# Will this change to a Trainium2 kernel pass its check?

The kernel runs 3 model parts in a row (aimv2, helium, llama1b) on the 8 cores of one Trainium2 chip. It is written with Tile and Bass and kept as a source tree under src/, which a build step joins into one file. The check builds it, runs it in the instruction-level simulator with the race detector on, and compares the outputs with a reference. The source before the change passes.

## The change

~~~diff
--- a/src/common/arena.py
+++ b/src/common/arena.py
@@ -20,12 +20,12 @@
     rows=(0, 1, 2, 3), q=4, k=5, v=6, table=7,
     scores=(0, 1, 2, 3), weights=(4, 7), mix=(5, 6), project=(7, 1, 2, 3),
     gate=(4, 4, 6, 4), up=(5, 5, 7, 5), hidden=(0, 1), down=((6, 7), (2, 3), (2, 3), (2, 3)),
-    fold=(2, 6, 2, 2), out=(2, 3, 0, 3),
+    fold=(2, 6, 2, 0), out=(2, 3, 0, 3),
 )
 HELIUM = SimpleNamespace(
     norm=(1, 0), raw=(6, 6, 4), swapped=(7, 7, 5), scores=((6, 7), (6, 7), (4, 5)), weights=(0, 1), project=(2, 6, 7),
 )
-LLAMA1B = SimpleNamespace(chain=3, qkv=2, past=2, values=2, keys=(4, 5))
+LLAMA1B = SimpleNamespace(chain=3, qkv=2, past=2, values=2, keys=(2, 3, 4, 5))
 class Arena:
     def __init__(self, nc, stack):
         self.nc = nc
--- a/src/helium/loads.py
+++ b/src/helium/loads.py
@@ -8,11 +8,13 @@
         src = k.ins[f"helium_w_{name}"][first : first + 1024, :].rearrange("(k p) c -> p k c", p=P)
         loads.append((w, w[:, :, c : c + n], src))
     return loads
-def load_angles(k, b, after):
+def load_angles(k, b):
     loads = [(raw, raw[:], k.ins[name][:, :].rearrange("(t p) c -> p t c", p=P)) for raw, name in ((b.cosn, "helium_cos"), (b.sinn, "helium_sin"))]
-    k.stream.load("load_angles", loads, after=after)
+    k.stream.load("load_angles", loads)
 def load_front(k, b, after):
-    k.stream.load("load_helium", rows(k, b, 0) + rows(k, b, 1), after=after)
+    low, high = rows(k, b, 0), rows(k, b, 1)
+    k.stream.load("load_helium", low[:1] + high, after=after)
+    k.stream.load("load_helium_kv", low[1:], queue="scalar", after=after)
 def load_back(k, b, after):
     src = k.ins["helium_w_o"][:, :].rearrange("(k p) c -> p k c", p=P)
     k.stream.load("load_helium_o", pieces(b.wo, b.wo[:], src, 8), after=after)
--- a/src/llama1b/cache.py
+++ b/src/llama1b/cache.py
@@ -19,5 +19,5 @@
     lane.over(bank, c.keysT)
 def steps(k, c):
     act, dve = (k.act, k.nc.scalar.copy), (k.dve, k.nc.vector.tensor_copy)
-    return [(turn, c, 2 * i, BANKS[i % 2], *(act, dve)[i % 2]) for i in range(4)]
+    return [(turn, c, 2 * i, BANKS[i], *(act, dve)[i % 2]) for i in range(4)]
 
--- a/src/llama1b/scores.py
+++ b/src/llama1b/scores.py
@@ -42,7 +42,7 @@
         nc.tensor.matmul(new[0:ROWS, 0:SEQS], c.spread[:, j * ROWS : (j + 1) * ROWS], c.knew[:], start=j == 0, stop=False)
     c.at["scored new"] = pe.add(nc.tensor.matmul(new[0:ROWS, 0:SEQS], ident[0:ROWS, 0:ROWS], k.consts.own_key[:], start=False, stop=True))
     pe.over(c.spread, c.knew, c.keysT, past, new)
-def weights(k, c):
+def exponents(k, c):
     nc, act, dve = k.nc, k.act, k.dve
     past, new = k.bank[PASTS], k.bank[NEW]
     dve.wait(c.at["scored"])
@@ -54,9 +54,11 @@
     act.wait(n)
     act.add(softmax.exponents(nc, c.weights[:, 0:PAST], past[0:ROWS, :], c.nmax[:, 2:3], c.rsum[:, 0:1]))
     n = act.add(softmax.exponents(nc, c.weights[:, PAST:], new[0:ROWS, 0:SEQS], c.nmax[:, 2:3], c.rsum[:, 1:2]))
-    k.give(n, PASTS, NEW)
+    c.at["powered"] = k.give(n, PASTS, NEW)
     act.over(past, new, c.nmax)
-    dve.wait(n)
+def divide(k, c):
+    nc, dve = k.nc, k.dve
+    dve.wait(c.at["powered"])
     n = dve.add(nc.vector.tensor_tensor(c.rsum[:, 2:3], c.rsum[:, 0:1], c.rsum[:, 1:2], ALU.add))
     dve.wait(n)
     c.at["weighed"] = softmax.divide(k, c.weights[:], c.rsum[:, 2:3], c.rinv[:])
--- a/src/schedule.py
+++ b/src/schedule.py
@@ -45,11 +45,11 @@
     return [
         (a_loads.load_entry, a),
         (consts.first,), CUT,
-        (a_loads.load_index,), (a_loads.load_mlp, a),
+        (a_loads.load_index,), (a_loads.load_mlp, a), (h_loads.load_angles, b),
         (warm, 7, 4), (turn, a, 0), (copy, a, 0, dve), (squares, a, 0), (warm, 7, 3), CUT,
         (gains.turn, 7, 1), CUT,
         (turn, a, 1), (copy, a, 1, dve), (squares, a, 1), (turn, a, 2), (copy, a, 2, dve), (squares, a, 2),
-        (turn, a, 3), (copy, a, 3, dve), (squares, a, 3), (warm, 7, 1), (a_norm.roots, a),
+        (turn, a, 3), (copy, a, 3, dve), (squares, a, 3), (warm, 7, 1), (a_norm.roots, a), (l_loads.load_cache, c, "k", [0], []),
         (a_loads.load_own, a),
         (consts.rest,), (h_weights.constants, b), CUT,
     ]
@@ -74,7 +74,7 @@
         (project, a, 1), (send_x1, a, 1), gain(dve, a.wg, range(3)), (mix, a, 0),
         (project, a, 2), (send_x1, a, 2), (send_mix, a, 0), gain(dve, a.wg, range(3, 8)), gain(act, a.wu, range(2)),
         (project, a, 3), (send_x1, a, 3), gain(dve, a.wu, range(4, 8)), gain(act, a.wu, range(2, 4)), (warm, 4, 6),
-        (sq, a, 1, dve), (h_loads.load_angles, b, [a.x1R[1]]), (h_loads.load_front, b, [a.x1R[1]]),
+        (sq, a, 1, dve), (h_loads.load_front, b, [a.x1R[1]]),
         (up, a, 1, 0), (sums, a, 1), (roots, a, 1), (up, a, 1, 1), (activate, a, 1),
         (up, a, 2, 0), (sq, a, 2, dve), (turn, a, 1), (h_weights.twice, b), (sums, a, 2), (roots, a, 2), (warm, 2, 1),
         (down, a, 1, dve, act), (send_down, a, 1),
@@ -91,26 +91,28 @@
     swap, values, table, rotate, own = h_qkv.swap, h_qkv.values, h_norm.table, h_qkv.rotate, h_project.own_columns
     mix = lambda t: [(h_att.mix, b, t, 0), (h_att.mix, b, t, 1), (h_att.send, b, t)]
     return [
-        (sq, a, b, 0, act), (h_loads.load_back, b, [a.zR[0]]), (l_loads.load_queries, c, [a.zR[0]]), (l_loads.load_cache, c, "k", [0], [a.zR[0]]),
+        (sq, a, b, 0, act), (h_loads.load_back, b, [a.zR[0]]), (l_loads.load_queries, c, [a.zR[0]]),
         (products, a, b, 0, 0), (sums, b, 0), (roots, b, 0), (products, a, b, 0, 1), (rounded, b, 0), (values, b, 0), (swap, b, 0), (table, b, 0),
         (turn, a, 3), (rotate, b, 0), (own, a, b, 0), (warm, 4, 3),
         (scores, b, 0, 0), (scores, b, 0, 1), (fold, a, 2), (send_z, a, 2), (warm, 4, 3), (divide, b, 0, 0), (weights, b, 0, 0, dve), (warm, 4, 1),
         (divide, b, 0, 1), (weights, b, 0, 1, dve), (warm, 4, 1), *mix(0),
-        (down, a, 3, dve, act), (send_down, a, 3), (a_up.squares, a, 0, act), (up, a, 0, 0), (a_up.sums, a, 0), (a_up.roots, a, 0), (a_fold.rows, a, 1),
+        (down, a, 3, dve, act), (send_down, a, 3), (a_up.squares, a, 0, act), (up, a, 0, 0), (a_fold.rows, a, 1),
         (sq, a, b, 1, dve), (products, a, b, 1, 0), (sums, b, 1), (roots, b, 1), (products, a, b, 1, 1), (rounded, b, 1), (values, b, 1),
+        (a_up.sums, a, 0), (a_up.roots, a, 0),
         (h_project.run, b, 0), (l_loads.load_front, c, [b.mixR[0]]), (l_loads.load_cache, c, "k", [1], [b.mixR[0]]),
-        (swap, b, 1), (l_enter.pick, b, c), (l_enter.send, c), (table, b, 1), (rotate, b, 1), (own, a, b, 1), (fold, a, 3), (send_z, a, 3),
-        (up, a, 0, 1), (a_up.activate, a, 0), keys[0], (scores, b, 1, 0), (scores, b, 1, 1), (a_fold.rows, a, 2), (a_fold.rows, a, 3),
-        (turn, a, 0), (divide, b, 1, 0), (divide, b, 1, 1), keys[1], (warm, 3, 2),
+        (swap, b, 1), (l_enter.pick, b, c), (l_enter.send, c), (table, b, 1), (rotate, b, 1), (own, a, b, 1),
+        (scores, b, 1, 0), (scores, b, 1, 1), keys[0], (fold, a, 3), (send_z, a, 3), keys[1], (up, a, 0, 1), (a_fold.rows, a, 2),
         (l_enter.gain, c), (l_loads.load_cache, c, "v", [0, 1], [c.xR]), (l_loads.load_back, c, [c.xR]),
-        (l_qkv.products, c, 0), (l_enter.sums, c), (l_enter.roots, c), (l_qkv.tables, c), (l_qkv.scale_tables, c), (l_qkv.products, c, 1),
-        (l_qkv.rotate, c), (weights, b, 1, 0, act), (weights, b, 1, 1, act), keys[2], keys[3], *mix(1), (outputs.send_first, a, b), (outputs.store_first, a, b),
-        (l_scores.spread, c), (warm, 2, 2), (l_scores.scores, c), (sq, a, b, 2, dve), (l_scores.weights, c),
-        (products, a, b, 2, 0), (sums, b, 2), (products, a, b, 2, 1), (rounded, b, 2), (l_mix.turn, c), (roots, b, 2), (values, b, 2), (swap, b, 2),
-        (l_mix.values, c), (table, b, 2), (rotate, b, 2), (own, a, b, 2), (warm, 6, 1), (l_mix.lift, c), (l_mix.send, c),
+        (divide, b, 1, 0), (divide, b, 1, 1), (l_qkv.products, c, 0), (l_enter.sums, c), (l_enter.roots, c), (a_up.activate, a, 0),
+        (l_qkv.tables, c), (l_qkv.scale_tables, c), (l_qkv.products, c, 1),
+        (l_qkv.rotate, c), (weights, b, 1, 0, act), (weights, b, 1, 1, act), keys[2], keys[3],
+        (l_scores.spread, c), *mix(1), (outputs.send_first, a, b), (turn, a, 0), (a_fold.rows, a, 3), (l_scores.scores, c), (sq, a, b, 2, dve),
+        (l_scores.exponents, c), (products, a, b, 2, 0), (sums, b, 2), (roots, b, 2), (products, a, b, 2, 1), (l_scores.divide, c), (rounded, b, 2),
+        (l_mix.turn, c), (table, b, 2), (swap, b, 2), (values, b, 2),
+        (l_mix.values, c), (rotate, b, 2), (own, a, b, 2), (warm, 6, 2), (l_mix.lift, c), (l_mix.send, c),
         (scores, b, 2, 0), (scores, b, 2, 1), (down, a, 0, dve, act), (send_down, a, 0), (divide, b, 2, 0), (divide, b, 2, 1),
-        (weights, b, 2, 0, dve), (weights, b, 2, 1, act), *mix(2), (l_project.run, b, c), (h_project.run, b, 1), (fold, a, 0), (a_fold.rows, a, 0),
-        (warm, 3, 6), (h_project.run, b, 2),
+        (weights, b, 2, 0, dve), (weights, b, 2, 1, act), *mix(2), (outputs.store_first, a, b), (l_project.run, b, c), (h_project.run, b, 1), (fold, a, 0),
+        (a_fold.rows, a, 0), (warm, 3, 2), (h_project.run, b, 2),
         (outputs.send_last, a, b, c), (outputs.store_last, a, b, c),
     ]
 
~~~

## Review

The diff reorders src/schedule.py around lines 45-115, drops the waits of load_angles and of the first load_cache, and changes arena slots fold and keys. Which steps stand before and after the moved loads, folds and turns in the source before the change?

~~~text
$ cat -n src/schedule.py | sed -n '40,118p'
40	            play(k, "aimv2", aimv2(k, a, b, c))
41	            play(k, "helium", helium(k, a, b, c))
42	def enter(k, a, b, c):
43	    dve = k.dve
44	    turn, copy, squares = a_norm.turn, a_norm.copy, a_norm.squares
45	    return [
46	        (a_loads.load_entry, a),
47	        (consts.first,), CUT,
48	        (a_loads.load_index,), (a_loads.load_mlp, a),
49	        (warm, 7, 4), (turn, a, 0), (copy, a, 0, dve), (squares, a, 0), (warm, 7, 3), CUT,
50	        (gains.turn, 7, 1), CUT,
51	        (turn, a, 1), (copy, a, 1, dve), (squares, a, 1), (turn, a, 2), (copy, a, 2, dve), (squares, a, 2),
52	        (turn, a, 3), (copy, a, 3, dve), (squares, a, 3), (warm, 7, 1), (a_norm.roots, a),
53	        (a_loads.load_own, a),
54	        (consts.rest,), (h_weights.constants, b), CUT,
55	    ]
56	def aimv2(k, a, b, c):
57	    act, dve = k.act, k.dve
58	    scores, exponents, weights, copy, mix, send_mix = a_att.scores, a_att.exponents, a_att.weights, a_att.copy, a_att.mix, a_att.send
59	    project, send_x1 = a_project.run, a_project.send
60	    gain = lambda lane, w, tiles: (a_up.gains, a, lane, w, tiles)
61	    scale = lambda lane, half, tiles: (h_weights.scale, b, lane, half, tiles)
62	    sq, up, sums, roots = a_up.squares, a_up.products, a_up.sums, a_up.roots
63	    activate, turn, down, send_down = a_up.activate, a_up.turn, a_down.run, a_down.send
64	    queries, keys, values = a_qkv.copy_queries, a_qkv.copy_keys, a_qkv.copy_values
65	    return [
66	        (a_qkv.gains_qk, a), (a_qkv.gains_v, a), (a_norm.diagonals, a), (a_qkv.products_qk, a),
67	        (a_qkv.products_v, a, range(6)), (queries, a, 1, 1), (keys, a), (queries, a, 2, 2),
68	        (scores, a, 1), (a_qkv.products_v, a, (6, 7)), (scores, a, 2), (scores, a, 3), (exponents, a, 1), (values, a),
69	        (queries, a, 0, 1), (scores, a, 0), (exponents, a, 2),
70	        (warm, 4, 2), (weights, a, 1), (exponents, a, 3), (warm, 5, 2), (copy, a, 1, dve), (mix, a, 1), (send_mix, a, 1),
71	        (weights, a, 2), (warm, 6, 1), (copy, a, 2, act), (exponents, a, 0), (mix, a, 2), (send_mix, a, 2),
72	        (weights, a, 3), (warm, 5, 2), (copy, a, 3, dve), (mix, a, 3), (send_mix, a, 3),
73	        (gains.turn, 4, 2), (weights, a, 0), (warm, 6, 1), (copy, a, 0, act), (warm, 4, 3),
74	        (project, a, 1), (send_x1, a, 1), gain(dve, a.wg, range(3)), (mix, a, 0),
75	        (project, a, 2), (send_x1, a, 2), (send_mix, a, 0), gain(dve, a.wg, range(3, 8)), gain(act, a.wu, range(2)),
76	        (project, a, 3), (send_x1, a, 3), gain(dve, a.wu, range(4, 8)), gain(act, a.wu, range(2, 4)), (warm, 4, 6),
77	        (sq, a, 1, dve), (h_loads.load_angles, b, [a.x1R[1]]), (h_loads.load_front, b, [a.x1R[1]]),
78	        (up, a, 1, 0), (sums, a, 1), (roots, a, 1), (up, a, 1, 1), (activate, a, 1),
79	        (up, a, 2, 0), (sq, a, 2, dve), (turn, a, 1), (h_weights.twice, b), (sums, a, 2), (roots, a, 2), (warm, 2, 1),
80	        (down, a, 1, dve, act), (send_down, a, 1),
81	        (up, a, 2, 1), scale(dve, 0, range(5)), (activate, a, 2), (sq, a, 3, act), (up, a, 3, 0), scale(dve, 0, (5, 6, 7)),
82	        (sums, a, 3), (roots, a, 3), (turn, a, 2), scale(act, 1, (0,)), (project, a, 0), scale(dve, 1, (5, 6, 7)), (warm, 2, 3),
83	        (a_fold.run, a, 1), (a_fold.send, a, 1), (send_x1, a, 0), scale(act, 1, (1, 2, 3)), (down, a, 2, act, act), (send_down, a, 2), scale(act, 1, (4,)),
84	        (h_weights.add_up, b, (0, 1, 2, 3, 5, 6, 7, 4)), (up, a, 3, 1), (h_weights.angles, b, (7, 6)), (activate, a, 3), (warm, 7, 1),
85	    ]
86	def helium(k, a, b, c):
87	    act, dve = k.act, k.dve
88	    scores, divide, weights, keys = h_att.scores, h_att.divide, h_att.weights, l_cache.steps(k, c)
89	    up, turn, down, send_down, fold, send_z = a_up.products, a_up.turn, a_down.run, a_down.send, a_fold.run, a_fold.send
90	    sq, products, sums, roots, rounded = h_norm.squares, h_qkv.products, h_norm.sums, h_norm.roots, h_qkv.rounded
91	    swap, values, table, rotate, own = h_qkv.swap, h_qkv.values, h_norm.table, h_qkv.rotate, h_project.own_columns
92	    mix = lambda t: [(h_att.mix, b, t, 0), (h_att.mix, b, t, 1), (h_att.send, b, t)]
93	    return [
94	        (sq, a, b, 0, act), (h_loads.load_back, b, [a.zR[0]]), (l_loads.load_queries, c, [a.zR[0]]), (l_loads.load_cache, c, "k", [0], [a.zR[0]]),
95	        (products, a, b, 0, 0), (sums, b, 0), (roots, b, 0), (products, a, b, 0, 1), (rounded, b, 0), (values, b, 0), (swap, b, 0), (table, b, 0),
96	        (turn, a, 3), (rotate, b, 0), (own, a, b, 0), (warm, 4, 3),
97	        (scores, b, 0, 0), (scores, b, 0, 1), (fold, a, 2), (send_z, a, 2), (warm, 4, 3), (divide, b, 0, 0), (weights, b, 0, 0, dve), (warm, 4, 1),
98	        (divide, b, 0, 1), (weights, b, 0, 1, dve), (warm, 4, 1), *mix(0),
99	        (down, a, 3, dve, act), (send_down, a, 3), (a_up.squares, a, 0, act), (up, a, 0, 0), (a_up.sums, a, 0), (a_up.roots, a, 0), (a_fold.rows, a, 1),
100	        (sq, a, b, 1, dve), (products, a, b, 1, 0), (sums, b, 1), (roots, b, 1), (products, a, b, 1, 1), (rounded, b, 1), (values, b, 1),
101	        (h_project.run, b, 0), (l_loads.load_front, c, [b.mixR[0]]), (l_loads.load_cache, c, "k", [1], [b.mixR[0]]),
102	        (swap, b, 1), (l_enter.pick, b, c), (l_enter.send, c), (table, b, 1), (rotate, b, 1), (own, a, b, 1), (fold, a, 3), (send_z, a, 3),
103	        (up, a, 0, 1), (a_up.activate, a, 0), keys[0], (scores, b, 1, 0), (scores, b, 1, 1), (a_fold.rows, a, 2), (a_fold.rows, a, 3),
104	        (turn, a, 0), (divide, b, 1, 0), (divide, b, 1, 1), keys[1], (warm, 3, 2),
105	        (l_enter.gain, c), (l_loads.load_cache, c, "v", [0, 1], [c.xR]), (l_loads.load_back, c, [c.xR]),
106	        (l_qkv.products, c, 0), (l_enter.sums, c), (l_enter.roots, c), (l_qkv.tables, c), (l_qkv.scale_tables, c), (l_qkv.products, c, 1),
107	        (l_qkv.rotate, c), (weights, b, 1, 0, act), (weights, b, 1, 1, act), keys[2], keys[3], *mix(1), (outputs.send_first, a, b), (outputs.store_first, a, b),
108	        (l_scores.spread, c), (warm, 2, 2), (l_scores.scores, c), (sq, a, b, 2, dve), (l_scores.weights, c),
109	        (products, a, b, 2, 0), (sums, b, 2), (products, a, b, 2, 1), (rounded, b, 2), (l_mix.turn, c), (roots, b, 2), (values, b, 2), (swap, b, 2),
110	        (l_mix.values, c), (table, b, 2), (rotate, b, 2), (own, a, b, 2), (warm, 6, 1), (l_mix.lift, c), (l_mix.send, c),
111	        (scores, b, 2, 0), (scores, b, 2, 1), (down, a, 0, dve, act), (send_down, a, 0), (divide, b, 2, 0), (divide, b, 2, 1),
112	        (weights, b, 2, 0, dve), (weights, b, 2, 1, act), *mix(2), (l_project.run, b, c), (h_project.run, b, 1), (fold, a, 0), (a_fold.rows, a, 0),
113	        (warm, 3, 6), (h_project.run, b, 2),
114	        (outputs.send_last, a, b, c), (outputs.store_last, a, b, c),
115	    ]
~~~

The lines give the old order: load_angles waited on a.x1R[1] at line 77, load_cache "k" [0] on a.zR[0] at line 94, and a_up.sums and roots for 0 stood in line 99. The diff moves slots in src/common/arena.py; how does the arena give out banks and bytes?

~~~text
$ cat -n src/common/arena.py | sed -n '1,80p'
1	from types import SimpleNamespace
2	from src.common.types import BF16, F32, P
3	SLAB = 207 * 1024
4	BANKS = 8
5	K = 1024
6	ENTRY, ENTRY_KEYS, ENTRY_END = 0, 16 * K, 24 * K
7	WEIGHTS1, WEIGHTS1_END = 24 * K, 49 * K
8	WORK1, WORK1_END = 49 * K, 88 * K
9	SOFTMAX1 = WORK1
10	HEADS1 = WORK1 + 8 * K
11	HIDDEN1, HIDDEN1_END = WORK1 + 12 * K, WORK1 + 12 * K + 7040
12	DOWN1 = WORK1_END - 11 * K
13	WEIGHTS2, WEIGHTS2_END = 88 * K, 112 * K
14	TWIN2, TWIN2_END = WEIGHTS2 + 8 * K, WEIGHTS2 + 16 * K
15	WORK2, WORK2_END = 112 * K, 132 * K
16	CONSTS, CONSTS_END = 132 * K, 136 * K
17	RECEIVE, RECEIVE_END = 136 * K, 206 * K
18	assert RECEIVE_END <= SLAB
19	AIMV2 = SimpleNamespace(
20	    rows=(0, 1, 2, 3), q=4, k=5, v=6, table=7,
21	    scores=(0, 1, 2, 3), weights=(4, 7), mix=(5, 6), project=(7, 1, 2, 3),
22	    gate=(4, 4, 6, 4), up=(5, 5, 7, 5), hidden=(0, 1), down=((6, 7), (2, 3), (2, 3), (2, 3)),
23	    fold=(2, 6, 2, 2), out=(2, 3, 0, 3),
24	)
25	HELIUM = SimpleNamespace(
26	    norm=(1, 0), raw=(6, 6, 4), swapped=(7, 7, 5), scores=((6, 7), (6, 7), (4, 5)), weights=(0, 1), project=(2, 6, 7),
27	)
28	LLAMA1B = SimpleNamespace(chain=3, qkv=2, past=2, values=2, keys=(4, 5))
29	class Arena:
30	    def __init__(self, nc, stack):
31	        self.nc = nc
32	        self.slab = stack.enter_context(nc.sbuf_tensor("slab", [P, SLAB // 2], BF16))
33	        self.base = nc.sbuf_base - SLAB
34	        self.bank = [stack.enter_context(nc.psum_tensor(f"bank{i}", [P, 512], F32)) for i in range(BANKS)]
35	        self.used = {}
36	    def place(self, name, shape, dtype, at, end=SLAB):
37	        size = 2 if dtype == BF16 else 4
38	        for n in shape[1:]:
39	            size *= n
40	        assert at % 64 == 0 and at + size <= end, (name, at, size, end)
41	        tensor = self.nc.alloc_sbuf_tensor_at(name, list(shape), dtype, offset=self.base + at)
42	        self.used[name] = (at, at + size)
43	        return tensor, -(-(at + size) // 64) * 64
44	    def lay(self, places, at, end, prefix=""):
45	        out = {}
46	        for name, (shape, dtype) in places.items():
47	            out[name], at = self.place(prefix + name, shape, dtype, at, end)
48	        return out, at
49	def wide(bank):
50	    return bank.bitcast(BF16)
~~~

The arena places tiles at fixed offsets in one slab and line 28 holds keys=(4, 5); it shows no check of overlap, and it does not show the bank users by step. From place and lay in arena.py: which lines of src/llama1b lay tiles at which offsets, and which give or take banks?

~~~text
$ grep -rnE '\.place\(|\.lay\(|[^_]LLAMA1B\.|\.(give|take|own|reclaim|free)\(|WEIGHTS[12]|WORK[12]|TWIN2|ENTRY|HEADS1|DOWN1' src/llama1b
src/llama1b/mix.py:4:BANK, MIX = LLAMA1B.chain, LLAMA1B.values
src/llama1b/mix.py:8:    k.take(pe, BANK)
src/llama1b/mix.py:17:    k.take(dve, "llama tables")
src/llama1b/mix.py:20:    c.at["weights turned"] = k.give(dve.add(nc.vector.tensor_copy(c.weightsT[:], past)), BANK)
src/llama1b/mix.py:26:    k.take(pe, MIX)
src/llama1b/mix.py:40:    c.at["mixed"] = k.give(act.add(nc.scalar.copy(c.mixq[:], src)), MIX)
src/llama1b/mix.py:45:    k.take(pe, BANK)
src/llama1b/mix.py:55:    k.give(act.add(nc.scalar.copy(c.mixs[:], bank[:, 0 : 2 * SEQS].rearrange("p (h b) -> p h b", h=2))), BANK)
src/llama1b/project.py:4:BANK = LLAMA1B.chain
src/llama1b/project.py:7:    k.take(k.pe, BANK)
src/llama1b/project.py:12:    k.give(k.act.add(nc.scalar.copy(c.ys[:], out)), BANK)
src/llama1b/plan.py:48:        self.lay(CACHE, arena.ENTRY, arena.ENTRY_END)
src/llama1b/plan.py:49:        self.lay(FRONT_A, arena.TWIN2, arena.TWIN2_END)
src/llama1b/plan.py:50:        self.lay(FRONT_B, arena.WEIGHTS1, arena.WEIGHTS1 + 6 * arena.K)
src/llama1b/plan.py:51:        self.lay(BACK, arena.RECEIVE, arena.RECEIVE + 8 * arena.K)
src/llama1b/plan.py:52:        self.lay(EARLY, work_at, arena.WORK2_END)
src/llama1b/plan.py:53:        self.lay(FRONT, arena.HIDDEN1, arena.HIDDEN1_END)
src/llama1b/plan.py:54:        self.lay(TAIL, self.receive(RECEIVE, receive_at, arena.RECEIVE_END), arena.SLAB)
src/llama1b/enter.py:5:BANK = LLAMA1B.chain
src/llama1b/enter.py:8:    k.take(k.pe, BANK)
src/llama1b/enter.py:16:    k.give(k.act.add(nc.scalar.copy(c.xs[:], bank[:, 0 : 2 * SEQS].rearrange("p (j c) -> p j c", j=2))), BANK)
src/llama1b/cache.py:4:BANKS = LLAMA1B.keys
src/llama1b/cache.py:7:    k.take(k.pe, number)
src/llama1b/cache.py:18:    c.at["keys", first] = k.give(lane.add(copy(dst, out)), number)
src/llama1b/scores.py:5:TURN, PASTS, NEW = LLAMA1B.chain, LLAMA1B.past, LLAMA1B.chain
src/llama1b/scores.py:9:    k.take(pe, TURN)
src/llama1b/scores.py:21:        k.take(lane, "llama tables")
src/llama1b/scores.py:31:    c.at["spread"] = k.give(tuple(done), TURN)
src/llama1b/scores.py:35:    k.take(pe, PASTS, NEW)
src/llama1b/scores.py:57:    k.give(n, PASTS, NEW)
src/llama1b/qkv.py:5:BANK = LLAMA1B.qkv
src/llama1b/qkv.py:14:    k.give(pool.add(g.memset(c.spread[:], 0.0)), "llama tables")
src/llama1b/qkv.py:23:        k.take(k.pe, BANK)
src/llama1b/qkv.py:43:    c.at["vnew"] = k.give(n, BANK)
~~~

The grep lists banks only for llama1b: keys banks are taken and given inside cache.py lines 7 to 18, CACHE lies at ENTRY, plan.py line 48. The users in aimv2 and helium stay open. Which key tiles and other cache tiles lie in ENTRY, at what sizes, and what lies in EARLY and FRONT?

~~~text
$ cat -n src/llama1b/plan.py | sed -n '1,72p'
1	from src.common import arena
2	from src.common.places import Places, per
3	from src.common.types import BF16, CORES, F32, P
4	from src.llama1b.config import HEAD, HEADS, KT, OUT, PAIRS, PAST, QUARTERS, ROWS, SEQS, TILES
5	CACHE = {
6	    **per(2, "kc", [P, SEQS // 2, TILES, HEAD], BF16),
7	    "vc": ([P, SEQS, TILES, HEAD], BF16),
8	    "keysT": ([P, PAIRS, PAST], BF16),
9	}
10	FRONT_A = {"wq": ([P, KT, HEADS * HEAD], BF16)}
11	FRONT_B = {"wkv": ([P, CORES, 2, 2, HEAD], BF16)}
12	BACK = {"wo": ([P, KT, OUT], BF16)}
13	EARLY = {
14	    "cosn": ([SEQS, 32], BF16),
15	    "sinn": ([SEQS, 32], BF16),
16	    "xs": ([P, 2, SEQS], BF16),
17	    "ownT": ([SEQS, QUARTERS, P], BF16),
18	    "mixq": ([P, QUARTERS, HEAD], BF16),
19	}
20	FRONT = {
21	    "trig": ([SEQS, 2, 2, 32], F32),
22	    "trigr": ([SEQS, 2, 2, 32], F32),
23	    "turnA": ([SEQS, HEADS + 1, HEAD], F32),
24	    "turnB": ([SEQS, HEADS + 1, HEAD], F32),
25	    "turned": ([SEQS, HEADS + 1, HEAD], BF16),
26	    "spread": ([P, PAIRS * (ROWS + 8)], BF16),
27	    "knew": ([P, SEQS], BF16),
28	    "vnew": ([SEQS, HEAD], BF16),
29	}
30	TAIL = {
31	    "sq": ([P, KT, SEQS], BF16),
32	    "xg": ([P, KT, SEQS], BF16),
33	    "weights": ([ROWS, PAST + SEQS], BF16),
34	    "weightsT": ([P, TILES, ROWS], BF16),
35	    "mixs": ([P, 2, SEQS], BF16),
36	    "ys": ([SEQS, OUT], BF16),
37	    "mean": ([SEQS, 1], F32),
38	    "r": ([SEQS, 1], F32),
39	    "nmax": ([ROWS, 3], F32),
40	    "rsum": ([ROWS, 3], F32),
41	    "rinv": ([ROWS, 1], F32),
42	}
43	RECEIVE = {"xR": ([P, CORES, 2, SEQS], BF16), "mixR": ([P, CORES, 2, SEQS], BF16), "yN": ([SEQS, CORES, OUT], BF16)}
44	class Plan(Places):
45	    def __init__(self, arena_, work_at, receive_at):
46	        super().__init__(arena_, "l_")
47	        self.at = {}
48	        self.lay(CACHE, arena.ENTRY, arena.ENTRY_END)
49	        self.lay(FRONT_A, arena.TWIN2, arena.TWIN2_END)
50	        self.lay(FRONT_B, arena.WEIGHTS1, arena.WEIGHTS1 + 6 * arena.K)
51	        self.lay(BACK, arena.RECEIVE, arena.RECEIVE + 8 * arena.K)
52	        self.lay(EARLY, work_at, arena.WORK2_END)
53	        self.lay(FRONT, arena.HIDDEN1, arena.HIDDEN1_END)
54	        self.lay(TAIL, self.receive(RECEIVE, receive_at, arena.RECEIVE_END), arena.SLAB)
~~~

CACHE lies at ENTRY in the order kc, vc, keysT, and FRONT lies at HIDDEN1, both shared regions by name; the lines do not show the sharers. The moves of turn(a, 0) and of load_cache touch both. What does src/aimv2/plan.py, whose path the diff's aimv2 steps share, place in ENTRY and HIDDEN1?

~~~text
$ cat -n src/aimv2/plan.py | sed -n '1,78p'
1	from src.aimv2.config import HIDDEN, KT, PARTS, STEP, TILES, TOKENS
2	from src.common import arena
3	from src.common.places import Places, per
4	from src.common.types import BF16, CORES, F32, P
5	ENTRY = {
6	    **per(TILES, "x", [P, KT * P], BF16),
7	    **per(2, "junk", [P, KT * P], BF16),
8	    "diag": ([P, 2, TILES, P], BF16),
9	    "table": ([P, TOKENS], F32),
10	}
11	TURNED = {"hT": ([P, KT, TOKENS], BF16)}
12	SQUARES = per(TILES, "sq", [P, KT, P], BF16)
13	WEIGHTS = {
14	    **per(PARTS, "w1", [P, 2, STEP, P], BF16),
15	    "w1v": ([P, KT, P], BF16),
16	    "wo": ([P, KT, P], BF16),
17	    "wg": ([P, KT, HIDDEN], BF16),
18	    "wu": ([P, KT, HIDDEN], BF16),
19	    "wd": ([P, 3, KT * P], BF16),
20	}
21	SOFTMAX = {**per(TILES, "P", [P, TOKENS], BF16), **per(TILES, "PT", [P, TILES, P], BF16)}
22	HEADS = {
23	    "qT": ([P, TOKENS], BF16),
24	    "kT": ([P, TOKENS], BF16),
25	    "v": ([P, TILES, P], BF16),
26	}
27	ROWS = {
28	    **per(2, "tanh", [P, HIDDEN], F32),
29	    **per(2, "gate", [P, HIDDEN], F32),
30	    **per(2, "hid", [P, HIDDEN], BF16),
31	}
32	WORK = {
33	    "xs": ([P, TILES, P], BF16),
34	    **per(TILES, "mixs", [P, P], BF16),
35	    **per(TILES, "x1f", [P, P], F32),
36	    **per(TILES, "x1s", [P, P], BF16),
37	    **per(TILES, "ys", [P, P], BF16),
38	    **per(TILES, "yn", [P, P], BF16),
39	    "ssq": ([P, TILES], F32),
40	    "r": ([P, TILES], F32),
41	    "high": ([P, TILES], BF16),
42	    "low": ([P, TILES], F32),
43	    **per(TILES, "nmax", [P, 1], F32),
44	    **per(TILES, "rsum", [P, 1], F32),
45	    **per(TILES, "rinv", [P, 1], F32),
46	    **per(TILES, "mean", [P, 1], F32),
47	    **per(TILES, "rh", [P, 1], F32),
48	    **per(TILES, "c", [P, 1], F32),
49	}
50	DOWN = {**per(TILES, "dns", [P, KT, P], BF16), **per(TILES, "hidT", [P, 3, P], BF16)}
51	RECEIVE = {
52	    **per(TILES, "mixR", [P, CORES, P], BF16),
53	    **per(TILES, "x1R", [P, CORES, P], BF16),
54	    **per(TILES, "dnR", [P, CORES, P], BF16),
55	    **per(TILES - 1, "zR", [P, CORES, P], BF16),
56	    **per(TILES, "yN", [P, CORES, P], BF16),
57	}
58	class Plan(Places):
59	    def __init__(self, arena_):
60	        super().__init__(arena_, "a_")
61	        self.at = {}
62	        self.lay(ENTRY, arena.ENTRY, arena.ENTRY_KEYS)
63	        self.lay(TURNED, arena.ENTRY_KEYS, arena.ENTRY_END)
64	        self.lay(SQUARES, arena.ENTRY_KEYS, arena.ENTRY_END)
65	        self.lay(WEIGHTS, arena.WEIGHTS1, arena.WEIGHTS1_END)
66	        self.lay(SOFTMAX, arena.SOFTMAX1, arena.HEADS1)
67	        self.lay(HEADS, arena.HEADS1, arena.HIDDEN1)
68	        self.lay(ROWS, arena.HIDDEN1, arena.HIDDEN1_END)
69	        self.lay(WORK, arena.HIDDEN1_END, arena.DOWN1)
70	        self.lay(DOWN, arena.DOWN1, arena.WORK1_END)
71	        self.receive_end = self.receive(RECEIVE, arena.RECEIVE, arena.RECEIVE_END)
~~~

Plan.py shows ENTRY holding x, junk, diag, table, hT and sq, and HIDDEN1 holding tanh, gate and hid, where llama1b lays trig, turned and spread. The diff moves a_up.activate for 0 behind l_qkv.products for c, 0. When does src/llama1b/qkv.py first write a tile of FRONT, and behind which wait?

~~~text
$ cat -n src/llama1b/qkv.py | sed -n '1,78p'
1	from src.common import matmul
2	from src.common.arena import LLAMA1B
3	from src.common.types import ACT, ALU
4	from src.llama1b.config import COLUMNS, HEAD, HEADS, KT, SEQS
5	BANK = LLAMA1B.qkv
6	N = HEADS + 1
7	def tables(k, c):
8	    g, pool = k.nc.gpsimd, k.pool
9	    for i, sign in enumerate((-1.0, 1.0)):
10	        pool.add(g.tensor_copy(c.trig[:, 0, i, :], c.cosn[:]))
11	        n = pool.add(g.tensor_scalar(c.trig[:, 1, i, :], c.sinn[:], sign, None, ALU.mult))
12	    c.at["trig"] = n
13	    pool.add(g.memset(c.ownT[:], 0.0))
14	    k.give(pool.add(g.memset(c.spread[:], 0.0)), "llama tables")
15	    pool.over(c.cosn, c.sinn, c.trig, c.spread, c.ownT)
16	def scale_tables(k, c):
17	    k.act.wait(c.at["rooted"], c.at["trig"])
18	    c.at["trigr"] = k.act.add(k.nc.scalar.activation(c.trigr[:], c.trig[:], ACT.Copy, scale=c.r[:]))
19	    k.act.over(c.r, c.trig, c.trigr)
20	def products(k, c, part):
21	    nc, bank, q = k.nc, k.bank[BANK][0:SEQS, :], HEADS * HEAD
22	    if part == 0:
23	        k.take(k.pe, BANK)
24	        k.pe.wait(c.at["gained"])
25	    for i in range(part * KT // 2, (part + 1) * KT // 2):
26	        nc.tensor.matmul(bank[:, 0:q], c.xg[:, i, :], c.wq[:, i, :], start=i == 0, stop=False)
27	        inst = nc.tensor.matmul(bank[:, q:COLUMNS], c.xg[:, i, :], c.wkv[:, i // 2, :, i % 2, :], start=False, stop=i == KT - 1)
28	    c.at["multiplied"] = k.pe.add(inst)
29	    k.pe.over(c.xg, c.wq, c.wkv, k.bank[BANK])
30	def rotate(k, c):
31	    nc, dve, bank = k.nc, k.dve, k.bank[BANK][0:SEQS, :]
32	    heads = bank[:, 0 : N * HEAD].rearrange("b (h s e) -> b h s e", h=N, s=2)
33	    cos = c.trigr[:, 0, :, :].unsqueeze(1).to_broadcast([SEQS, N, 2, 32])
34	    turnA, turnB = (x[:].rearrange("b h (s e) -> b h s e", s=2) for x in (c.turnA, c.turnB))
35	    dve.wait(c.at["multiplied"], c.at["trigr"])
36	    dve.add(nc.vector.tensor_tensor(turnA, heads, cos, ALU.mult))
37	    for s in range(2):
38	        sin = c.trigr[:, 1, s, :].unsqueeze(1).to_broadcast([SEQS, N, 32])
39	        n = dve.add(nc.vector.tensor_tensor(turnB[:, :, s, :], heads[:, :, 1 - s, :], sin, ALU.mult))
40	    dve.wait(n)
41	    c.at["rotated"] = dve.add(nc.vector.tensor_tensor(c.turned[:], c.turnA[:], c.turnB[:], ALU.add))
42	    n = dve.add(nc.vector.tensor_scalar(c.vnew[:], bank[:, N * HEAD : COLUMNS], c.r[:], None, ALU.mult))
43	    c.at["vnew"] = k.give(n, BANK)
44	    dve.over(k.bank[BANK], c.r, c.trigr, c.vnew, c.turnA, c.turnB, c.turned)
~~~

Lines 7 to 15 of qkv.py show tables writing trig and spread on pool with no wait of their own; products at line 20 writes no FRONT tile. The activate step for a, 0 now comes just before tables, its turn later. On which engines does src/aimv2/mlp_up.py write tanh, gate and hid, and what do sums, activate and turn wait on?

~~~text
$ cat -n src/aimv2/mlp_up.py | sed -n '1,80p'
1	from src.aimv2.config import EPS, GAIN_M, HID, HIDDEN, KT, STAT, turn_of
2	from src.common import matmul, norms
3	from src.common.arena import AIMV2, wide
4	from src.common.types import ACT, ALU, P
5	GATE, UP, TURN = AIMV2.gate, AIMV2.up, AIMV2.hidden
6	def gains(k, p, lane, w, tiles):
7	    for i in tiles:
8	        g = k.consts.gains1[:, GAIN_M + i : GAIN_M + i + 1]
9	        if lane is k.act:
10	            n = lane.add(k.nc.scalar.activation(w[:, i, :], w[:, i, :], ACT.Copy, scale=g))
11	        else:
12	            n = lane.add(lane.engine.tensor_scalar(w[:, i, :], w[:, i, :], g, None, ALU.mult))
13	        p.at["gained", id(w), i] = n
14	    lane.over(w)
15	def squares(k, p, t, lane):
16	    p.at["squared", t] = norms.square(k, lane, p.sq[t][:], p.x1R[t][:])
17	    lane.over(p.x1R[t], p.sq[t])
18	def products(k, p, t, part):
19	    nc, i = k.nc, turn_of(t) % 2
20	    gate, up = k.bank[GATE[t]], k.bank[UP[t]]
21	    if part == 0:
22	        k.take(k.pe, GATE[t], UP[t])
23	    for j in range(part * KT // 2, (part + 1) * KT // 2):
24	        one = dict(start=j == 0, stop=j == KT - 1)
25	        k.pe.wait(p.at.get(("gained", id(p.wg), j)), p.at.get(("gained", id(p.wu), j)))
26	        nc.tensor.matmul(gate[:, 0:HIDDEN], p.x1R[t][:, j, :], p.wg[:, j, :], **one)
27	        inst = nc.tensor.matmul(up[:, 0:HIDDEN], p.x1R[t][:, j, :], p.wu[:, j, :], **one)
28	    p.at["multiplied", t] = k.pe.add(inst)
29	    k.pe.over(p.x1R[t], p.wg, p.wu, gate, up)
30	def sums(k, p, t):
31	    p.at["summed", t] = norms.sums(k, TURN[turn_of(t) % 2], p.sq[t], STAT, p.at["squared", t])
32	def roots(k, p, t):
33	    n = norms.root(k, TURN[turn_of(t) % 2], p.mean[t], p.rh[t], 4 * EPS, p.at["summed", t])
34	    p.at["rooted", t] = n
35	    k.dve.wait(n)
36	    p.at["halved", t] = k.dve.add(k.nc.vector.scalar_tensor_tensor(p.c[t][:], p.rh[t][:], 2.0, p.rh[t][:], ALU.mult, ALU.mult))
37	    k.dve.over(p.rh[t], p.c[t])
38	def activate(k, p, t):
39	    nc, i = k.nc, turn_of(t) % 2
40	    gate, up = k.bank[GATE[t]], k.bank[UP[t]]
41	    k.take(k.act, ("tanh", i))
42	    k.act.wait(p.at["multiplied", t], p.at["rooted", t])
43	    n = k.act.add(nc.scalar.activation(p.tanh[i][:], gate[:, 0:HIDDEN], ACT.Tanh, scale=p.rh[t][:]))
44	    k.act.over(p.rh[t])
45	    k.take(k.dve, ("gate", i), ("hid", i))
46	    k.dve.wait(n)
47	    n = k.dve.add(nc.vector.scalar_tensor_tensor(p.gate[i][:], p.tanh[i][:], 1.0, gate[:, 0:HIDDEN], ALU.add, ALU.mult))
48	    k.give(n, GATE[t], ("tanh", i))
49	    k.dve.over(gate, p.tanh[i])
50	    k.dve.wait(n, p.at["halved", t])
51	    n = k.dve.add(nc.vector.scalar_tensor_tensor(p.hid[i][:], up[:, 0:HIDDEN], p.c[t][:], p.gate[i][:], ALU.mult, ALU.mult))
52	    p.at["hidden", t] = k.give(n, UP[t], ("gate", i))
53	    k.dve.over(up, p.gate[i], p.c[t], p.hid[i])
54	def turn(k, p, t):
55	    nc, i = k.nc, turn_of(t) % 2
56	    bank = k.bank[TURN[i]]
57	    out = wide(bank)[:, 0 : 3 * P].rearrange("p (j c) -> p j c", j=3)
58	    k.take(k.pe, TURN[i])
59	    k.pe.wait(p.at["hidden", t])
60	    n = k.pe.add(matmul.turn_blocks(nc, out, p.hid[i], k.consts.ident, HID))
61	    k.give(n, ("hid", i))
62	    k.pe.over(p.hid[i])
63	    k.act.wait(n)
64	    k.act.add(nc.scalar.copy(p.hidT[t][:, 0:2, :], out[:, 0:2, :]))
65	    p.at["turned", t] = k.give(k.act.add(nc.scalar.copy(p.hidT[t][0:96, 2, :], out[0:96, 2, :])), TURN[i])
66	    k.act.over(bank, p.hidT[t])
~~~

The lines show activate on act and dve with tanh, gate and hid at index turn_of(t) % 2, and sums and turn on bank TURN of the same index. Trig and spread on pool carry no explicit wait, and load_cache gets an empty list. Where are over, take, give, load and per defined?

~~~text
$ grep -rnE 'def (over|take|give|load|wait|add|lay|receive|per|turn_of|load_angles|load_cache|twice|angles|sums|root|play|__init__)\b|^(SEQS|PAST|TILES|HEADS|HEAD|PAIRS|ROWS|HIDDEN|TOKENS|KT)\b|self\.lay\(arena|self\.lay\(' src
src/aimv2/config.py:1:TOKENS, WIDTH, HEAD, HIDDEN = 512, 1024, 128, 352
src/aimv2/config.py:2:TILES = TOKENS // 128
src/aimv2/config.py:4:KT = WIDTH // 128
src/aimv2/config.py:11:def turn_of(t):
src/aimv2/plan.py:22:HEADS = {
src/aimv2/plan.py:27:ROWS = {
src/aimv2/plan.py:59:    def __init__(self, arena_):
src/aimv2/plan.py:62:        self.lay(ENTRY, arena.ENTRY, arena.ENTRY_KEYS)
src/aimv2/plan.py:63:        self.lay(TURNED, arena.ENTRY_KEYS, arena.ENTRY_END)
src/aimv2/plan.py:64:        self.lay(SQUARES, arena.ENTRY_KEYS, arena.ENTRY_END)
src/aimv2/plan.py:65:        self.lay(WEIGHTS, arena.WEIGHTS1, arena.WEIGHTS1_END)
src/aimv2/plan.py:66:        self.lay(SOFTMAX, arena.SOFTMAX1, arena.HEADS1)
src/aimv2/plan.py:67:        self.lay(HEADS, arena.HEADS1, arena.HIDDEN1)
src/aimv2/plan.py:68:        self.lay(ROWS, arena.HIDDEN1, arena.HIDDEN1_END)
src/aimv2/plan.py:69:        self.lay(WORK, arena.HIDDEN1_END, arena.DOWN1)
src/aimv2/plan.py:70:        self.lay(DOWN, arena.DOWN1, arena.WORK1_END)
src/aimv2/mlp_up.py:30:def sums(k, p, t):
src/common/arena.py:30:    def __init__(self, nc, stack):
src/common/arena.py:44:    def lay(self, places, at, end, prefix=""):
src/common/gains.py:10:    def __init__(self, arena_, at, end):
src/common/core.py:6:    def __init__(self, tc, ins, outs, stack):
src/common/core.py:15:    def take(self, lane, *names):
src/common/core.py:24:    def give(self, mark, *names):
src/common/stream.py:4:    def __init__(self, tc):
src/common/stream.py:9:    def load(self, name, loads, queue="sync", after=()):
src/common/lanes.py:15:    def __init__(self, tc, engine, name):
src/common/lanes.py:20:    def add(self, inst):
src/common/lanes.py:24:    def wait(self, *marks):
src/common/lanes.py:31:    def over(self, *tensors):
src/common/lanes.py:34:    def __init__(self, tc):
src/common/consts.py:21:    def __init__(self, arena_, touched):
src/common/places.py:1:def per(n, name, shape, dtype):
src/common/places.py:4:    def __init__(self, arena_, prefix):
src/common/places.py:6:    def lay(self, places, at, end):
src/common/places.py:14:    def receive(self, places, at, end):
src/common/places.py:16:        at = self.lay(places, at, end)
src/common/exchange.py:8:    def __init__(self, tc, handle):
src/common/play.py:3:def play(k, name, steps):
src/common/norms.py:18:def sums(k, number, sq, stat, squared):
src/common/norms.py:25:def root(k, number, mean, r, eps, summed):
(69 lines in all)
~~~

The grep points to lanes.py lines 15-34, stream.py line 9 and core.py lines 15-24; its printed lines did not show SEQS or the helium layout, which stays open. Take and wait alone showed no guard for trig, spread or the first kc load. From lines 20-31: what do add, wait and over register, and do they order tensors that share bytes?

~~~text
$ cat -n src/common/lanes.py | sed -n '1,60p'
1	from contextlib import contextmanager
2	from dataclasses import dataclass
3	@dataclass(frozen=True)
4	class Mark:
5	    lane: "Lane"
6	    section: int
7	    n: int
8	def flat(marks):
9	    for m in marks:
10	        if isinstance(m, tuple):
11	            yield from flat(m)
12	        elif m is not None:
13	            yield m
14	class Lane:
15	    def __init__(self, tc, engine, name):
16	        self.engine, self.sem = engine, tc.alloc_semaphore(name)
17	        self.n, self.section, self.done = 0, 0, None
18	    def begin(self, section, done):
19	        self.n, self.section, self.done = 0, section, done
20	    def add(self, inst):
21	        inst.then_inc(self.sem, 1)
22	        self.n += 1
23	        return Mark(self, self.section, self.n)
24	    def wait(self, *marks):
25	        last = {}
26	        for m in flat(marks):
27	            if m.section == self.section and m.n > last.get(m.lane.sem.num, m).n - 1:
28	                last[m.lane.sem.num] = m
29	        for m in last.values():
30	            self.engine.wait_ge(m.lane.sem, m.n)
31	    def over(self, *tensors):
32	        self.done.setdefault((self.sem, self.n), []).extend(t[:] for t in tensors)
33	class Lanes:
34	    def __init__(self, tc):
35	        nc = tc.nc
36	        self.tc, self.sections = tc, 0
37	        self.touched = {}
38	        self.pe = Lane(tc, nc.tensor, "pe")
39	        self.act = Lane(tc, nc.scalar, "act")
40	        self.dve = Lane(tc, nc.vector, "dve")
41	        self.pool = Lane(tc, nc.gpsimd, "pool")
42	        self.all = (self.pe, self.act, self.dve, self.pool)
43	    @contextmanager
44	    def section(self, name):
45	        self.sections += 1
46	        self.touched.clear()
47	        done = {}
48	        for lane in self.all:
49	            lane.begin(self.sections, done)
50	        with self.tc.tile_critical(name=name, done=done):
51	            yield
52	            for lane in self.all:
53	                if lane.n:
54	                    lane.over(*self.touched.values())
~~~

Lanes shows a wait only against marks of the same section, and over only files tensors in done, so no add orders shared bytes. By plan.py terms spread starts at 512+512+1280+1280+640 = 4224 if HEADS is likely 4 and HEAD 64, and gate 1 starts at 4*1408-1408 = 4224. Which pool steps and waits stand in src?

~~~text
$ grep -rnE '\bpool\.wait|k\.pool\b|k\.take\(pool|, pool = |^HEAD, |^HEADS|HEADS, .*=|SEQS, .*=|SEQS =' src
src/aimv2/norm.py:27:    k.pool.wait(*(p.at["squared", t] for t in range(TILES)))
src/aimv2/norm.py:28:    n = k.pool.add(norms.add_eps(k.nc.gpsimd, p.ssq[:], p.ssq[:], EPS))
src/aimv2/norm.py:29:    k.pool.wait(n)
src/aimv2/norm.py:30:    k.pool.add(norms.inverse_root(k, p.r[:], p.ssq[:]))
src/aimv2/norm.py:31:    k.pool.over(p.ssq, p.r)
src/aimv2/plan.py:22:HEADS = {
src/common/arena.py:10:HEADS1 = WORK1 + 8 * K
src/common/consts.py:32:    k.pool.wait(n)
src/common/consts.py:33:    k.pool.add(nc.gpsimd.affine_select(c.ident[:], c.ones[:], [[-1, P]], ALU.is_equal, 0.0, base=0, channel_multiplier=1))
src/common/consts.py:34:    k.pool.add(nc.gpsimd.memset(c.exponent[:], -0.5))
src/common/consts.py:38:    k.pool.add(g.memset(c.zeros[:], 0.0))
src/common/consts.py:40:        k.pool.add(g.memset(c.stat[:, i : i + 1], value))
src/common/consts.py:41:    n = k.pool.add(g.tensor_scalar(c.swap[:], c.ones[:], -1.0, None, ALU.mult))
src/common/consts.py:42:    k.pool.wait(n)
src/common/consts.py:43:    k.pool.add(g.affine_select(c.causal[:], c.zeros[:], [[-1, P]], ALU.is_ge, NEG, base=0, channel_multiplier=1))
src/common/consts.py:45:    k.pool.add(g.affine_select(pairs[:, :, 0], pairs[:, :, 0], [[-2, 64]], ALU.is_equal, 0.0, base=-1, channel_multiplier=1))
src/common/consts.py:46:    k.pool.add(g.affine_select(pairs[:, :, 1], c.ones[:, 0:64], [[-2, 64]], ALU.is_equal, 0.0, base=0, channel_multiplier=1))
src/common/consts.py:47:    k.pool.add(g.affine_select(c.pick[:], c.ones[:, 0:16], [[-2, 16]], ALU.is_equal, 0.0, base=-1, channel_multiplier=1))
src/common/consts.py:49:    k.pool.add(g.affine_select(c.select[:], src, [[-1, 2], [-2, 2], [-32, 4]], ALU.is_equal, 0.0, base=0, channel_multiplier=1))
src/common/consts.py:50:    n = k.pool.add(g.affine_select(c.own_key[:], c.zeros[0:64, 0:16], [[-4, 16]], ALU.is_ge, NEG, base=0, channel_multiplier=1))
src/common/consts.py:51:    k.pool.wait(n)
src/common/consts.py:52:    k.pool.add(g.affine_select(c.own_key[:], c.own_key[:], [[4, 16]], ALU.is_ge, NEG, base=3, channel_multiplier=-1))
src/common/norms.py:30:    k.pool.wait(n)
src/common/norms.py:31:    n = k.pool.add(inverse_root(k, r[:], mean[:]))
src/common/norms.py:32:    k.pool.over(mean, r)
src/llama1b/mix.py:35:            inst = nc.tensor.matmul(mix[32 * q : 32 * q + HEADS, block(g)], weights, c.vc[:, b, t, :], start=False, stop=last)
src/llama1b/config.py:1:SEQS, WIDTH, HEAD, HEADS, PAST = 16, 2048, 64, 4, 512
src/llama1b/qkv.py:8:    g, pool = k.nc.gpsimd, k.pool
src/helium/project.py:6:    b.at["owned", t] = k.pool.add(k.nc.gpsimd.tensor_copy(b.zown[t][:], a.zR[t][:, ds(k.own_slot, 2), :]))
src/helium/project.py:7:    k.pool.over(b.zown[t], a.zR[t])
src/helium/project.py:13:    matmul.accumulate(nc, out, [(b.mixR[t][:, i // HEADS, i % HEADS, :], b.wo[:, i, :]) for i in range(OUT_KT)], stop=False)
src/helium/attention.py:12:    nc.tensor.matmul(bank[:, 0:keys], b.qkT[:, h, t * P : keys], b.qkT[:, HEADS, 0:keys], start=True, stop=False)
src/helium/weights.py:23:            n = k.pool.add(k.nc.gpsimd.tensor_copy(b.twice[:, i, :, :, s], raw[:]))
src/helium/weights.py:25:    k.pool.over(b.cosn, b.sinn, b.twice)
src/helium/weights.py:42:    k.pool.add(k.nc.gpsimd.memset(b.onesf[:], 1.0))
src/helium/weights.py:43:    k.pool.over(b.onesf)
~~~

The list shows no pool wait in a_fold or l_enter; norms.py lines 30-31 hold pool.wait and inverse_root, and config gives HEADS 4, HEAD 64, so spread does start at gate 1's byte 4224. Which lane makes the mark n that root hands to pool?

~~~text
$ cat -n src/common/norms.py | sed -n '1,45p'
1	from src.common import matmul
2	from src.common.types import ACT, ALU
3	def square_rows(nc, junk, ssq, x, width):
4	    return nc.scalar.activation(junk, x, ACT.Square, scale=width**-0.5, accum_out=ssq)
5	def square_rows_with_eps(nc, junk, mean, x, width, eps):
6	    return nc.vector.tensor_tensor_reduce(junk, x, x, 1.0 / width, eps, ALU.mult, ALU.add, mean)
7	def add_eps(engine, out, mean, eps):
8	    return engine.tensor_scalar(out, mean, eps, None, ALU.add)
9	def inverse_root(k, r, shifted):
10	    exponent = k.consts.exponent[0 : r.shape[0], 0 : r.shape[1]]
11	    return k.nc.gpsimd.tensor_tensor(r, shifted, exponent, ALU.pow)
12	def scale_rows(nc, engine, out, x, r):
13	    return engine.tensor_scalar(out, x, r, None, ALU.mult)
14	def square(k, lane, sq, x):
15	    if lane is k.act:
16	        return lane.add(k.nc.scalar.activation(sq, x, ACT.Square))
17	    return lane.add(k.nc.vector.tensor_tensor(sq, x, x, ALU.mult))
18	def sums(k, number, sq, stat, squared):
19	    bank, column, rows = k.bank[number], k.consts.stat[:, stat : stat + 1], sq.shape[2]
20	    k.take(k.pe, number)
21	    k.pe.wait(squared)
22	    n = k.pe.add(matmul.accumulate(k.nc, bank[0:rows, 0:1], [(sq[:, j, :], column) for j in range(sq.shape[1])]))
23	    k.pe.over(sq, bank)
24	    return n
25	def root(k, number, mean, r, eps, summed):
26	    bank, rows = k.bank[number], mean.shape[0]
27	    k.dve.wait(summed)
28	    n = k.give(k.dve.add(add_eps(k.nc.vector, mean[:], bank[0:rows, 0:1], eps)), number)
29	    k.dve.over(bank)
30	    k.pool.wait(n)
31	    n = k.pool.add(inverse_root(k, r[:], mean[:]))
32	    k.pool.over(mean, r)
33	    return n
~~~

Lines 28-31 of norms.py show the mark on dve: the old pool.wait in l_enter.roots followed dve's gate 1 read by order, the new one comes before activate. Also open: load_angles and kc without after, the scalar queue for helium_kv, and fold bank 0. How does stream.load in src/common/stream.py order a load with earlier readers of its bytes?

~~~text
$ cat -n src/common/stream.py | sed -n '1,40p'
1	RING = 12
2	WINDOW = 0
3	class Stream:
4	    def __init__(self, tc):
5	        self.tc, self.nc = tc, tc.nc
6	        self.ring = [tc.alloc_semaphore(f"load{i}") for i in range(RING)]
7	        self.total = [0] * RING
8	        self.next = 0
9	    def load(self, name, loads, queue="sync", after=()):
10	        done, count, engine, window = {}, {}, getattr(self.nc, queue), WINDOW
11	        with self.tc.tile_critical(name=name, done=done):
12	            if after:
13	                engine.keepalive_nop([engine.lower_ap(t[:]) for t in after])
14	                done[self.ring[self.next % RING], 16] = [t[:] for t in after]
15	            listed = {(self.next + j) % RING for j in range(len(loads))}
16	            for tensor, dst, src in loads:
17	                i, behind = self.next % RING, (self.next - window) % RING
18	                if window:
19	                    engine.wait_ge(self.ring[behind], count.get(behind, 0 if behind in listed else self.total[behind]))
20	                self.next += 1
21	                count[i] = count.get(i, 0) + 16
22	                self.total[i] += 16
23	                engine.dma_start(dst, src).then_inc(self.ring[i], 16)
24	                done.setdefault((self.ring[i], count[i]), []).append(tensor[:])
25	def pieces(tensor, dst, src, step):
26	    n = dst.shape[1]
27	    return [(tensor, dst[:, i : min(i + step, n)], src[:, i : min(i + step, n)]) for i in range(0, n, step)]
~~~

In stream.py each load is a tile_critical with its tensors in done, so order with earlier readers of its bytes is likely left to Tile; those lines do not show Tile's part. The strongest finding is spread against gate 1. Does the check of the changed kernel report that race?

## Verdict

1. The change moves (a_up.activate, a, 0) from before keys[0] to between l_enter.roots and l_qkv.tables.
2. plan.py lays aimv2 ROWS and llama1b FRONT at HIDDEN1. With HIDDEN 352, gate 1 starts at 1408+1408+1408 = 4224 and ends at 5632. With HEADS 4, HEAD 64, SEQS 16, spread starts at 512+512+1280+1280+640 = 4224. Slot 0 likely has turn 3, index 1, since turn_of's body was not read.
3. activate writes and reads gate 1 on dve (mlp_up.py 47, 51). tables clears spread on pool with no wait (qkv.py 14); lanes.py add and over place none.
4. Before, activate preceded l_enter.roots on dve, which likely uses norms.root: its pool.wait on a dve mark (norms.py 28-30) covered the gate access before pool reached tables.
5. Now that mark precedes activate; tables follows with no later pool wait on dve. The clear and the gate accesses are unordered: a data race.
6. keysT starts at 16 K like sq, but sums for 0 still precedes keys[0], whose cache.py body was not read.
7. Open: the first kc load over x (Tile's order in stream.py), the angles' bytes, the scalar queue sharing the ring, fold bank 0, key banks 2 and 3, and late turn and rows. They weigh less than step 5.

Forecast: data race.

## The check

~~~text
tile_stack_aimv2_helium_llama1b.py: 45 modules, 1639 lines
E   concourse.bass_interp.WorkerRaceCondition: Worker process crashed during simulation: 1 (exit code 1), 2 (exit code 1), 4 (exit code 1), 5 (exit code 1), 6 (exit code 1), 7 (exit code 1), 8 (exit code 1)
E   Worker 1 raised bass_rust.RaceCondition: Single-core race (core 0)
E   WRITE(timed_kernel/l_spread_311) without proper synchronization with prior op WRITE(timed_kernel/a_gate1_141) which is DVE instruction #144, but this WRITE is only synchronized with DVE instructions through #143.
E   Prior Instruction I-1809 : DVE TensorScalarPtr wait:S[pe]>=108 out=[dt.float32@timed_kernel/a_gate1_141_set:[[352, 128], [1, 352]]] in=[dt.float32@timed_kernel/a_tanh1_139_set:[[352, 128], [1, 352]], 1, dt.float32@bank4_set:[[512, 128], [1, 352]]] op0=AluOpType.add reverse0=False op1=AluOpType.mult reverse1=False apply_transpose=False is_tensor_scalar_addr=False is_scalar_tensor_tensor=True is_tensor_tensor_scan=False negate_second_output=False  update:S[dve]++1 layer=timed_kernel
E   Current Instruction I-1817 :  PL Memset out=[dt.bfloat16@timed_kernel/l_spread_311_set:[[576, 128], [1, 576]]] mode=Const constant=0  update:S[pool]++1 layer=timed_kernel
E   Prior WRITE AP: PhysicalAccessPattern(ap=[[352, 128], [1, 352]], offset=0, dtype=dt.float32, dynamic_ap_info=None, memref='timed_kernel/a_gate1_141', memsetref='timed_kernel/a_gate1_141_set', shape_register=None, bass_ap=None)
E   Current WRITE AP: PhysicalAccessPattern(ap=[[576, 128], [1, 576]], offset=0, dtype=dt.bfloat16, dynamic_ap_info=None, memref='timed_kernel/l_spread_311', memsetref='timed_kernel/l_spread_311_set', shape_register=None, bass_ap=None)
E   Shadow view of prior WRITE:540
E   Shadow view of current WRITE:995
E   Prior Instruction Traceback:
E     File "test_sim_stack_aimv2_helium_llama1b.py", line 1161, in test_tile_stack_aimv2_helium_llama1b
E       _rtest()
E     File "test_sim_stack_aimv2_helium_llama1b.py", line 867, in test_tile_stack_aimv2_helium_llama1b
E       _ret = tile_stack_aimv2_helium_llama1b_kernel(tc, ins, outs)
E     File "src/main.py:14, in tile_stack_aimv2_helium_llama1b_kernel
E       schedule__run(tc, ins, outs)
E     File "src/schedule.py:41, in schedule__run
E       common_play__play(k, "helium", schedule__helium(k, a, b, c))
E     File "src/common/play.py:17, in common_play__play
E       flush()
E     File "src/common/play.py:10, in flush
E       fn(k, *args)
E     File "src/aimv2/mlp_up.py:47, in aimv2_mlp_up__activate
E       n = k.dve.add(nc.vector.scalar_tensor_tensor(p.gate[i][:], p.tanh[i][:], 1.0, gate[:, 0:aimv2_config__HIDDEN], common_types__ALU.add, common_types__ALU.mult))
E   Current Instruction Traceback:
E     File "test_sim_stack_aimv2_helium_llama1b.py", line 1161, in test_tile_stack_aimv2_helium_llama1b
E       _rtest()
E     File "test_sim_stack_aimv2_helium_llama1b.py", line 867, in test_tile_stack_aimv2_helium_llama1b
E       _ret = tile_stack_aimv2_helium_llama1b_kernel(tc, ins, outs)
E     File "src/main.py:14, in tile_stack_aimv2_helium_llama1b_kernel
E       schedule__run(tc, ins, outs)
E     File "src/schedule.py:41, in schedule__run
E       common_play__play(k, "helium", schedule__helium(k, a, b, c))
E     File "src/common/play.py:17, in common_play__play
E       flush()
E     File "src/common/play.py:10, in flush
E       fn(k, *args)
E     File "src/llama1b/qkv.py:14, in llama1b_qkv__tables
E       k.give(pool.add(g.memset(c.spread[:], 0.0)), "llama tables")
E   caused by RuntimeError: in instruction I-1817: OpDebugInfo(OpDebugInfoData { op_name: None, tensorizer_id: None, filename: Some("tile_stack_aimv2_helium_llama1b.py"), lineno: Some(1410), bass_funcname: Some("llama1b_qkv__tables"), kernel_name: Some("test_tile_stack_aimv2_helium_llama1b:timed_kernel"), 
E   (The other workers' errors are in this exception's `raised`, and on stderr.)
1 failed
~~~

## Finding the cause

The message names the clear of l_spread at qkv.py 14 against dve instruction 144, the write of a_gate1 at mlp_up.py 47, with pool ordered through dve 143. The activate step gives ("gate", 1) at line 52. Can take in src/common/core.py make pool wait on that mark from tables?

~~~text
$ cat -n src/common/core.py | sed -n '1,40p'
1	from src.common.arena import Arena
2	from src.common.consts import Consts
3	from src.common.lanes import Lanes
4	from src.common.stream import Stream
5	class Core(Lanes):
6	    def __init__(self, tc, ins, outs, stack):
7	        super().__init__(tc)
8	        self.nc, self.ins, self.outs = tc.nc, ins, outs
9	        self.arena = Arena(tc.nc, stack)
10	        self.bank = self.arena.bank
11	        self.consts = Consts(self.arena, self.touched)
12	        self.stream = Stream(tc)
13	        self.exchange = None
14	        self.held, self.busy = {}, set()
15	    def take(self, lane, *names):
16	        self.wait_for(lane, *names)
17	        for name in names:
18	            if isinstance(name, int):
19	                assert name not in self.busy, f"bank {name} is still in use"
20	                self.busy.add(name)
21	    def wait_for(self, lane, *names):
22	        assert not self.busy & set(names), f"of banks {names} one is still in use"
23	        lane.wait(*(self.held.get(name) for name in names))
24	    def give(self, mark, *names):
25	        for name in names:
26	            self.held[name] = mark
27	            self.busy.discard(name)
28	        return mark
~~~

The message puts the racing clear of l_spread after activate in the order of the steps, with pool ordered through dve 143. Tables itself carries only c. Would the steps of src/llama1b/enter.py allow the activate step to stand before l_enter.roots?

~~~text
$ cat -n src/llama1b/enter.py | sed -n '1,50p'
1	from src.common import norms
2	from src.common.arena import LLAMA1B
3	from src.common.types import ALU, CORES, P
4	from src.llama1b.config import EPS, GAIN, KT, SEQS, STAT
5	BANK = LLAMA1B.chain
6	def pick(k, b, c):
7	    nc, bank = k.nc, k.bank[BANK]
8	    k.take(k.pe, BANK)
9	    k.pe.wait(b.at["projected", 0])
10	    for j in range(2):
11	        columns = b.ys[0][:].rearrange("t (p j) -> t j p", j=2)[:, j, :]
12	        inst = nc.tensor.matmul(bank[:, j * SEQS : (j + 1) * SEQS], columns, k.consts.pick[:], start=True, stop=True)
13	    n = k.pe.add(inst)
14	    k.pe.over(b.ys[0])
15	    k.act.wait(n)
16	    k.give(k.act.add(nc.scalar.copy(c.xs[:], bank[:, 0 : 2 * SEQS].rearrange("p (j c) -> p j c", j=2))), BANK)
17	    k.act.over(bank, c.xs)
18	def send(k, c):
19	    k.exchange.gather(c.xR[:], c.xs[:], "R p j c -> S p R j c")
20	def gain(k, c):
21	    columns = k.consts.gains2[:, GAIN : GAIN + KT].rearrange("p (j r) -> p r j", j=2).unsqueeze(3).to_broadcast([P, CORES, 2, SEQS])
22	    out = c.xg[:].rearrange("p (r j) b -> p r j b", j=2)
23	    c.at["gained"] = k.dve.add(k.nc.vector.tensor_tensor(out, c.xR[:], columns, ALU.mult))
24	    k.dve.over(c.xg)
25	    x = c.xR[:].rearrange("p r j c -> p (r j) c")
26	    c.at["squared"] = k.dve.add(k.nc.vector.tensor_tensor(c.sq[:], x, x, ALU.mult))
27	    k.dve.over(c.xR, c.sq)
28	def sums(k, c):
29	    c.at["summed"] = norms.sums(k, BANK, c.sq, STAT, c.at["squared"])
30	def roots(k, c):
31	    c.at["rooted"] = norms.root(k, BANK, c.mean, c.r, EPS, c.at["summed"])
~~~

Core lines 15-28 show that take on a name which is no bank waits on the held mark, and enter.py shows that an earlier activate would sit ahead of the llama root on dve. Since send_first now precedes a_fold.rows for 3, which tiles does fold write or read around that step?

~~~text
$ grep -rnE 'def (send_first|store_first|send_last|store_last|rows|run|send)\b|rows|yn\b|yN|zR|dnR|turn_of|return' src
src/main.py:12:    return spec
src/aimv2/norm.py:6:    bank = k.bank[AIMV2.rows[t]]
src/aimv2/norm.py:8:    rows = p.x[t][:].rearrange("t (a p b) -> t a b p", a=PARTS, b=STEP)
src/aimv2/norm.py:10:        inst = k.nc.tensor.transpose(out[:, i, :], rows[:, i // STEP, i % STEP, :], k.consts.ident[:])
src/aimv2/norm.py:14:    bank = k.bank[AIMV2.rows[t]]
src/aimv2/norm.py:24:    p.at["squared", t] = k.act.add(norms.square_rows(k.nc, junk[:], p.ssq[:, t : t + 1], p.x[t][:], WIDTH))
src/aimv2/config.py:11:def turn_of(t):
src/aimv2/config.py:12:    return ORDER.index(t)
src/aimv2/project.py:5:def run(k, p, t):
src/aimv2/project.py:17:def send(k, p, t):
src/aimv2/plan.py:38:    **per(TILES, "yn", [P, P], BF16),
src/aimv2/plan.py:54:    **per(TILES, "dnR", [P, CORES, P], BF16),
src/aimv2/plan.py:55:    **per(TILES - 1, "zR", [P, CORES, P], BF16),
src/aimv2/plan.py:56:    **per(TILES, "yN", [P, CORES, P], BF16),
src/aimv2/fold.py:4:def run(k, p, t):
src/aimv2/fold.py:8:    n = k.pe.add(matmul.accumulate(nc, out, [(k.consts.ident[:], p.dnR[t][:, r, :]) for r in range(CORES)]))
src/aimv2/fold.py:9:    k.pe.over(p.dnR[t])
src/aimv2/fold.py:14:def send(k, p, t):
src/aimv2/fold.py:15:    k.exchange.gather(p.zR[t - 1][:], p.ys[t][:], "R p c -> S p R c")
src/aimv2/fold.py:16:def rows(k, p, t):
src/aimv2/fold.py:24:    k.give(k.act.add(nc.scalar.copy(p.yn[t][:], out)), number)
src/aimv2/fold.py:25:    k.act.over(bank, p.yn[t])
src/aimv2/attention.py:1:from src.aimv2.config import TOKENS, turn_of
src/aimv2/attention.py:16:    number = AIMV2.weights[turn_of(t) % 2]
src/aimv2/attention.py:20:    number = AIMV2.weights[turn_of(t) % 2]
src/aimv2/attention.py:23:    number = AIMV2.mix[turn_of(t) % 2]
src/aimv2/attention.py:29:def send(k, p, t):
src/aimv2/mlp_down.py:5:def run(k, p, t, *lanes):
src/aimv2/mlp_down.py:22:def send(k, p, t):
src/aimv2/mlp_down.py:23:    k.exchange.scatter(p.dnR[t][:], p.dns[t][:], "R p S c -> S p R c")
src/aimv2/mlp_up.py:1:from src.aimv2.config import EPS, GAIN_M, HID, HIDDEN, KT, STAT, turn_of
src/aimv2/mlp_up.py:19:    nc, i = k.nc, turn_of(t) % 2
src/aimv2/mlp_up.py:31:    p.at["summed", t] = norms.sums(k, TURN[turn_of(t) % 2], p.sq[t], STAT, p.at["squared", t])
src/aimv2/mlp_up.py:33:    n = norms.root(k, TURN[turn_of(t) % 2], p.mean[t], p.rh[t], 4 * EPS, p.at["summed", t])
src/aimv2/mlp_up.py:39:    nc, i = k.nc, turn_of(t) % 2
src/aimv2/mlp_up.py:55:    nc, i = k.nc, turn_of(t) % 2
src/aimv2/loads.py:6:    rows = [(p.x[t], p.x[t][:], x[t * P : (t + 1) * P, :]) for t in range(TILES)]
src/aimv2/loads.py:11:    k.stream.load("load_entry", rows + weights)
src/aimv2/qkv.py:8:    return k.consts.gains1[:, column : column + 1]
src/outputs.py:2:def rows(a, t):
(150 lines in all)
~~~

The change also splits the llama softmax and moves l_scores.spread next to mix. Does src/llama1b/scores.py wait on the spread tables by name, so that a take in tables keeps the chain, and does anything there write FRONT tiles over gate or hid?

~~~text
$ cat -n src/llama1b/scores.py | sed -n '1,66p'
1	from src.common import softmax
2	from src.common.arena import LLAMA1B, wide
3	from src.common.types import ACT, ALU
4	from src.llama1b.config import HEAD, HEADS, PAIRS, PAST, ROWS, SCALE, SEQS
5	TURN, PASTS, NEW = LLAMA1B.chain, LLAMA1B.past, LLAMA1B.chain
6	def spread(k, c):
7	    nc, pe, act, dve = k.nc, k.pe, k.act, k.dve
8	    bank, ident = k.bank[TURN], k.consts.ident
9	    k.take(pe, TURN)
10	    pe.wait(c.at["rotated"])
11	    out = wide(bank)[:, 0 : (HEADS + 1) * SEQS].rearrange("p (h b) -> p h b", h=HEADS + 1)
12	    for h in range(HEADS + 1):
13	        for s in range(2):
14	            inst = nc.tensor.transpose(out[s * HEAD : (s + 1) * HEAD, h, :], c.turned[:, h, :], ident[0:SEQS, 0:SEQS])
15	    n = pe.add(inst)
16	    pe.over(c.turned)
17	    matrix = c.spread[:].rearrange("p (j c) -> p j c", j=PAIRS)
18	    done = []
19	    for s, lane in enumerate((act, dve)):
20	        lane.wait(n)
21	        k.take(lane, "llama tables")
22	        rows = slice(s * HEAD, (s + 1) * HEAD)
23	        dst, src = matrix[rows, :, 4 * s : 4 * s + HEADS], out[rows, 0:HEADS, s::2].rearrange("p h j -> p j h")
24	        if lane is act:
25	            lane.add(nc.scalar.activation(dst, src, ACT.Copy, scale=SCALE))
26	            done.append(lane.add(nc.scalar.copy(c.knew[rows, :], out[rows, HEADS, :])))
27	        else:
28	            lane.add(nc.vector.tensor_scalar(dst, src, SCALE, None, ALU.mult))
29	            done.append(lane.add(nc.vector.tensor_copy(c.knew[rows, :], out[rows, HEADS, :])))
30	        lane.over(bank, c.spread, c.knew)
31	    c.at["spread"] = k.give(tuple(done), TURN)
32	def scores(k, c):
33	    nc, pe = k.nc, k.pe
34	    past, new, ident = k.bank[PASTS], k.bank[NEW], k.consts.ident
35	    k.take(pe, PASTS, NEW)
36	    pe.wait(c.at["spread"], *(c.at[x] for x in c.at if x[0] == "keys"))
37	    for j in range(PAIRS):
38	        one = dict(start=j == 0, stop=j == PAIRS - 1)
39	        inst = nc.tensor.matmul(past[0:ROWS, :], c.spread[:, j * ROWS : (j + 1) * ROWS], c.keysT[:, j, :], **one)
40	    c.at["scored"] = pe.add(inst)
41	    for j in range(PAIRS):
42	        nc.tensor.matmul(new[0:ROWS, 0:SEQS], c.spread[:, j * ROWS : (j + 1) * ROWS], c.knew[:], start=j == 0, stop=False)
43	    c.at["scored new"] = pe.add(nc.tensor.matmul(new[0:ROWS, 0:SEQS], ident[0:ROWS, 0:ROWS], k.consts.own_key[:], start=False, stop=True))
44	    pe.over(c.spread, c.knew, c.keysT, past, new)
45	def exponents(k, c):
46	    nc, act, dve = k.nc, k.act, k.dve
47	    past, new = k.bank[PASTS], k.bank[NEW]
48	    dve.wait(c.at["scored"])
49	    dve.add(softmax.negated_max(nc, c.nmax[:, 0:1], past[0:ROWS, :]))
50	    dve.wait(c.at["scored new"])
51	    n = dve.add(softmax.negated_max(nc, c.nmax[:, 1:2], new[0:ROWS, 0:SEQS]))
52	    dve.wait(n)
53	    n = dve.add(nc.vector.tensor_tensor(c.nmax[:, 2:3], c.nmax[:, 0:1], c.nmax[:, 1:2], ALU.min))
54	    act.wait(n)
55	    act.add(softmax.exponents(nc, c.weights[:, 0:PAST], past[0:ROWS, :], c.nmax[:, 2:3], c.rsum[:, 0:1]))
56	    n = act.add(softmax.exponents(nc, c.weights[:, PAST:], new[0:ROWS, 0:SEQS], c.nmax[:, 2:3], c.rsum[:, 1:2]))
57	    c.at["powered"] = k.give(n, PASTS, NEW)
58	    act.over(past, new, c.nmax)
59	def divide(k, c):
60	    nc, dve = k.nc, k.dve
61	    dve.wait(c.at["powered"])
62	    n = dve.add(nc.vector.tensor_tensor(c.rsum[:, 2:3], c.rsum[:, 0:1], c.rsum[:, 1:2], ALU.add))
63	    dve.wait(n)
64	    c.at["weighed"] = softmax.divide(k, c.weights[:], c.rsum[:, 2:3], c.rinv[:])
65	    dve.over(c.weights, c.rsum, c.rinv)
~~~

The scores lines show spread taking "llama tables" before it writes spread and knew, so a wait put before that give covers both tiles; gate or hid are not written elsewhere in them. The grep showed outputs.py with rows(a, t) and yn in plan.py. Does send_first read yn of slot 3, whose a_fold.rows now stands later?

~~~text
$ cat -n src/outputs.py | sed -n '1,45p'
1	from src.common.types import P
2	def rows(a, t):
3	    return a.yN[t], lambda r: a.yN[t][:, r, :], a.yn[t][:]
4	def block(b, t):
5	    return b.yN[t], lambda r: b.yN[t][:, r, :], b.ys[t][:]
6	def y0(k, a, t):
7	    return k.outs[0][t * P : (t + 1) * P, :].rearrange("p (r c) -> p r c", c=P), a.yN[t][:]
8	def y1(k, b, t):
9	    return k.outs[1][t * P : (t + 1) * P, :], b.yN[t][:]
10	def send_first(k, a, b):
11	    k.exchange.collect([rows(a, 1), rows(a, 2), rows(a, 3), block(b, 0)])
12	def store_first(k, a, b):
13	    k.exchange.store([y0(k, a, 1), y0(k, a, 2), y0(k, a, 3), y1(k, b, 0)])
14	def send_last(k, a, b, c):
15	    k.exchange.gather(c.yN[:], c.ys[:], "R b c -> S b R c")
16	    k.exchange.collect([rows(a, 0), block(b, 1), block(b, 2)])
17	    k.exchange.close()
18	def store_last(k, a, b, c):
19	    sp = k.nc.sync
20	    early = a.mixR + a.x1R + a.dnR + a.zR + a.yN[1:] + b.mixR + b.yN[:1] + [c.xR, c.mixR, *c.kc, c.vc, c.wo, c.wq, c.wkv, b.wo]
21	    sp.keepalive_nop([sp.lower_ap(t[:]) for t in early])
22	    k.exchange.store([y0(k, a, 0), y1(k, b, 1), (k.outs[2][:, :], c.yN[:]), y1(k, b, 2)])
~~~

The same grep listed src/aimv2/fold.py with the writer of yn on act at line 24. Does rows take its bank through take, so that the late step for slot 3 is ordered there?

~~~text
$ cat -n src/aimv2/fold.py | sed -n '1,30p'
1	from src.common import matmul
2	from src.common.arena import AIMV2, wide
3	from src.common.types import ALU, CORES, P
4	def run(k, p, t):
5	    nc, number, bank = k.nc, AIMV2.fold[t], k.bank[AIMV2.fold[t]]
6	    out = bank[:, 0:P]
7	    k.take(k.pe, number)
8	    n = k.pe.add(matmul.accumulate(nc, out, [(k.consts.ident[:], p.dnR[t][:, r, :]) for r in range(CORES)]))
9	    k.pe.over(p.dnR[t])
10	    k.dve.wait(n)
11	    p.at["folded", t] = n = k.dve.add(nc.vector.tensor_tensor(p.ys[t][:], out, p.x1f[t][:], ALU.add))
12	    k.give(n, number)
13	    k.dve.over(bank, p.x1f[t], p.ys[t])
14	def send(k, p, t):
15	    k.exchange.gather(p.zR[t - 1][:], p.ys[t][:], "R p c -> S p R c")
16	def rows(k, p, t):
17	    nc, number, bank = k.nc, AIMV2.out[t], k.bank[AIMV2.out[t]]
18	    out = wide(bank)[:, 0:P]
19	    k.take(k.pe, number)
20	    k.pe.wait(p.at["folded", t])
21	    n = k.pe.add(nc.tensor.transpose(out, p.ys[t][:], k.consts.ident[:]))
22	    k.pe.over(p.ys[t])
23	    k.act.wait(n)
24	    k.give(k.act.add(nc.scalar.copy(p.yn[t][:], out)), number)
25	    k.act.over(bank, p.yn[t])
~~~

Fold and outputs show that send_first collects yn[3] while rows for 3 now stands after it in the helium list, so send_first could meet yn[3] unwritten. Does play in src/common/play.py keep loads and exchanges in list order among the steps, or defer them past the section?

~~~text
$ cat -n src/common/play.py | sed -n '1,25p'
1	CUT = "cut"
2	OUTSIDE = ("send", "store", "load")
3	def play(k, name, steps):
4	    inside, count = [], 0
5	    def flush():
6	        nonlocal count
7	        if inside:
8	            with k.section(f"{name}{count}"):
9	                for fn, *args in inside:
10	                    fn(k, *args)
11	            inside.clear()
12	            count += 1
13	    for step in steps:
14	        if step == CUT:
15	            flush()
16	        elif step[0].__name__.split("__")[-1].startswith(OUTSIDE):
17	            flush()
18	            step[0](k, *step[1:])
19	        else:
20	            inside.append(step)
21	    flush()
~~~

Whether send_first may stand before a_fold.rows for 3 also depends on the exchange that it calls. How does collect in src/common/exchange.py read its sources: at once on an engine, or in a later critical that Tile orders against the writers?

~~~text
$ cat -n src/common/exchange.py | sed -n '1,70p'
1	from contextlib import contextmanager
2	from concourse import mybir
3	from concourse.libnrt import ArmIdentity
4	from concourse.replica_groups import get_dma_mask_from_physical
5	from src.common.types import CORES, EVERYONE
6	NODE = 128
7	class Exchange:
8	    def __init__(self, tc, handle):
9	        self.tc, self.cc = tc, handle
10	        self.free = list(handle.sems)
11	        self.sent, self.count, self.sources = self.free.pop(0), 0, []
12	        self.where = {arm.logical: arm.pa for arm in (ArmIdentity(i, n=NODE) for i in range(NODE))}
13	        masks = [get_dma_mask_from_physical(self.where[r].phys, self.where[0].phys) for r in range(CORES)]
14	        self.arrivals = sum(bin(mask).count("1") for mask in masks)
15	    def broadcast(self, received, sent, **pattern):
16	        sem = self.free.pop(0)
17	        inc = self.cc.remote_dma_broadcast_einops(received, sent, remote_sem=sem, local_sem=self.sent, **pattern)
18	        self.count += self.tc.nc.gpsimd.remote_dma_broadcast_local_sem_inc
19	        self.sources.append(sent)
20	        self.cc.wait_inc(sem, inc, acquire=[received])
21	    def gather(self, received, sent, pattern):
22	        self.broadcast(received, sent, repeat=pattern)
23	    def scatter(self, received, sent, pattern):
24	        self.broadcast(received, sent, rearrange=pattern)
25	    def close(self):
26	        self.cc.wait_inc(self.sent, self.count, acquire_for_writing=self.sources, block_collective=True)
27	    def arms(self, engine):
28	        for arm in self.tc.SwitchCoreId([engine], n=NODE):
29	            rank = arm.logical % CORES
30	            yield arm, rank, self.where[arm.logical - rank]
31	    def collect(self, moves):
32	        sems = [self.free.pop(0) for _ in moves]
33	        for arm, rank, root in self.arms(mybir.EngineType.Pool):
34	            mask = get_dma_mask_from_physical(arm.pa.phys, root.phys)
35	            for sem, (_, slot, sent) in zip(sems, moves):
36	                self.cc.remote_dma(slot(rank), sent, remote_sem=sem, pid=root.pnc, routing_id=root.rid, dma_engine_mask=mask)
37	            if rank == 0:
38	                for sem, (buffer, _, _) in zip(sems, moves):
39	                    self.cc.wait_inc(sem, self.arrivals, acquire=[buffer[:]])
40	    def store(self, pairs):
41	        for _, rank, _ in self.arms(mybir.EngineType.SP):
42	            if rank == 0:
43	                for dst, src in pairs:
44	                    self.tc.nc.sync.dma_start(dst, src)
45	@contextmanager
46	def opened(tc, buffers, count):
47	    with tc.collective(replica_groups=EVERYONE, shared_outs=[b[:] for b in buffers], sems=count) as handle:
48	        yield Exchange(tc, handle)
~~~

Play lines 13-21 run sends in list order between sections, so send_first reads yn[3] before rows for 3 writes it, a second fault. Left from the diff: load_angles now runs in enter. Where does helium lay cosn and sinn?

~~~text
$ grep -rnE 'cosn|sinn|self\.lay|twice|: \(\[|super\(\)\.__init__|_at|per\(' src/helium/plan.py
6:    "wqkv": ([P, KT, COLUMNS], BF16),
7:    "wtwin": ([P, KT, COLUMNS], BF16),
8:    "wo": ([P, OUT_KT, OUT], BF16),
11:    "cosn": ([P, TILES, 64], BF16),
12:    "sinn": ([P, TILES, 64], BF16),
13:    "twice": ([P, 2, TILES, 64, 2], BF16),
14:    "angles": ([P, 2, TILES * P], BF16),
15:    "onesf": ([P, P], F32),
16:    "qkT": ([P, HEADS + 1, TILES * P], BF16),
17:    "v": ([P, TILES, P], BF16),
18:    **per(TILES, "zown", [P, 2, P], BF16),
19:    **per(TILES, "diag", [P, P], F32),
20:    **per(2, "qkb", [P, 3 * P], BF16),
21:    **per(TILES, "mixs", [P, HEADS, P], BF16),
22:    **per(TILES, "ys", [P, OUT], BF16),
23:    **per(TILES, "mean", [P, 1], F32),
24:    **per(TILES, "r", [P, 1], F32),
25:    **per(TILES, "rq", [P, 1], F32),
26:    **per(TILES * HEADS, "shift", [P, 1], F32),
27:    **per(TILES * HEADS, "nmax", [P, 1], F32),
28:    **per(TILES * HEADS, "rsum", [P, 1], F32),
29:    **per(TILES * HEADS, "rinv", [P, 1], F32),
31:SOFTMAX = {**per(3, "P", [P, TILES * P], BF16), **per(3, "PT", [P, TILES, P], BF16)}
32:SQUARES = per(2, "sq", [P, KT, P], BF16)
33:ROTARY = {"turnA": ([P, 3, P], F32), "turnB": ([P, 3, P], F32)}
34:KEYS = {"turnK": ([P, P], F32)}
36:    **per(TILES, "mixR", [P, CORES, HEADS, P], BF16),
37:    **per(TILES, "yN", [P, CORES, OUT], BF16),
40:    def __init__(self, arena_, receive_at):
41:        super().__init__(arena_, "h_")
43:        self.lay(WEIGHTS, arena.WEIGHTS2, arena.WEIGHTS2_END)
44:        self.work_end = self.lay({**WORK, **KEYS}, arena.WORK2, arena.WORK2_END)
45:        self.lay(ROTARY, self.lay(SOFTMAX, arena.SOFTMAX1, arena.HEADS1), arena.HEADS1)
46:        self.lay(SQUARES, arena.HEADS1, arena.HIDDEN1)
47:        self.receive_end = self.receive(RECEIVE, receive_at, arena.RECEIVE_END)
~~~

The load of kc part 0 now stands in enter with no after, over bytes 0 to 4096 of ENTRY, where x of slots 0 and 1 lie. Which lines of aimv2 read or write x, junk, diag and table, and do any belong to a step after enter?

~~~text
$ grep -rnE 'p\.(x|junk|diag|table)(\[|0|\b)|c\.kc|a\.x\[' src
src/aimv2/norm.py:8:    rows = p.x[t][:].rearrange("t (a p b) -> t a b p", a=PARTS, b=STEP)
src/aimv2/norm.py:12:    k.pe.over(p.x[t], bank)
src/aimv2/norm.py:22:    junk = p.junk[t % 2]
src/aimv2/norm.py:24:    p.at["squared", t] = k.act.add(norms.square_rows(k.nc, junk[:], p.ssq[:, t : t + 1], p.x[t][:], WIDTH))
src/aimv2/norm.py:25:    k.act.over(p.x[t], junk, p.ssq)
src/aimv2/norm.py:36:        inst = nc.vector.tensor_scalar(p.diag[:, 0, t, :], ident, p.r[:, t : t + 1], SCALE**0.5, ALU.mult, ALU.mult)
src/aimv2/norm.py:42:        p.at["spread", 1] = dve.add(nc.vector.tensor_scalar(p.diag[:, 1, t, :], ident, p.low[:, t : t + 1], None, ALU.mult))
src/aimv2/norm.py:43:    dve.over(p.r, p.high, p.low, p.diag)
src/aimv2/norm.py:49:        diag = p.diag[:, i, :, :].rearrange("p t c -> p (t c)")
src/aimv2/norm.py:51:    k.pe.over(p.diag)
src/aimv2/norm.py:53:    p.at["tabled"] = k.give(k.act.add(k.nc.scalar.copy(p.table[:], bank[:, 0:TOKENS])), number)
src/aimv2/norm.py:54:    k.act.over(bank, p.table)
src/aimv2/loads.py:6:    rows = [(p.x[t], p.x[t][:], x[t * P : (t + 1) * P, :]) for t in range(TILES)]
src/aimv2/qkv.py:47:    mark = k.dve.add(k.nc.vector.tensor_tensor(p.qT[:, cols], k.bank[Q][:, cols], p.table[:, cols], ALU.mult))
src/aimv2/qkv.py:51:    k.dve.over(k.bank[Q], p.qT, p.table)
src/aimv2/qkv.py:54:    p.at["k"] = k.give(k.dve.add(k.nc.vector.tensor_tensor(p.kT[:], k.bank[K][:], p.table[:], ALU.mult)), K)
src/outputs.py:20:    early = a.mixR + a.x1R + a.dnR + a.zR + a.yN[1:] + b.mixR + b.yN[:1] + [c.xR, c.mixR, *c.kc, c.vc, c.wo, c.wq, c.wkv, b.wo]
src/llama1b/cache.py:6:    nc, bank, half = k.nc, k.bank[number], c.kc[first // (PAIRS // 2)]
src/llama1b/loads.py:7:    both = [(c.kc[i], c.kc[i][:], src[:, i * n : (i + 1) * n]) for i in range(2)] if which == "k" else pieces(c.vc, c.vc[:], src, n)
~~~

The first grep places cosn and sinn in WORK2 of helium; the second finds x in norm.py and loads.py, no read of x after enter in those lines. Open remain the scalar queue's shared ring and Tile's own ordering. Does a pool wait on the gate mark, with yn[3] written before its send, let the kernel pass?

The message names the pool clear of l_spread (qkv.py 14) and dve instruction 144, the a_gate1 write (mlp_up.py 47); both start at byte 4224 of HIDDEN1. The change put activate for 0 after l_enter.roots, whose pool.wait (norms.py 30) reaches dve 143, and tables has no wait of its own. A take of ("gate", 1), given at mlp_up.py 52, orders the clear after dve's last read of gate 1 and keeps the new order. The same line group hides a second fault: play.py 16-18 issues send_first in list order, and the change put a_fold.rows for 3, which writes yn[3] (fold.py 24), after that send, although outputs.py 11 collects yn[3]. It goes back before mix(1), behind spread, which has given bank 3.

~~~diff
--- a/src/llama1b/qkv.py
+++ b/src/llama1b/qkv.py
@@ -11,6 +11,7 @@
         n = pool.add(g.tensor_scalar(c.trig[:, 1, i, :], c.sinn[:], sign, None, ALU.mult))
     c.at["trig"] = n
     pool.add(g.memset(c.ownT[:], 0.0))
+    k.take(pool, ("gate", 1))
     k.give(pool.add(g.memset(c.spread[:], 0.0)), "llama tables")
     pool.over(c.cosn, c.sinn, c.trig, c.spread, c.ownT)
 def scale_tables(k, c):
--- a/src/schedule.py
+++ b/src/schedule.py
@@ -106,7 +106,7 @@
         (divide, b, 1, 0), (divide, b, 1, 1), (l_qkv.products, c, 0), (l_enter.sums, c), (l_enter.roots, c), (a_up.activate, a, 0),
         (l_qkv.tables, c), (l_qkv.scale_tables, c), (l_qkv.products, c, 1),
         (l_qkv.rotate, c), (weights, b, 1, 0, act), (weights, b, 1, 1, act), keys[2], keys[3],
-        (l_scores.spread, c), *mix(1), (outputs.send_first, a, b), (turn, a, 0), (a_fold.rows, a, 3), (l_scores.scores, c), (sq, a, b, 2, dve),
+        (l_scores.spread, c), (a_fold.rows, a, 3), *mix(1), (outputs.send_first, a, b), (turn, a, 0), (l_scores.scores, c), (sq, a, b, 2, dve),
         (l_scores.exponents, c), (products, a, b, 2, 0), (sums, b, 2), (roots, b, 2), (products, a, b, 2, 1), (l_scores.divide, c), (rounded, b, 2),
         (l_mix.turn, c), (table, b, 2), (swap, b, 2), (values, b, 2),
         (l_mix.values, c), (rotate, b, 2), (own, a, b, 2), (warm, 6, 2), (l_mix.lift, c), (l_mix.send, c),
~~~

The check likely passes: the pool clear of spread waits for dve's last access to gate 1, and yn[3] is written before send_first reads it. The remaining risk is another hazard of the moved loads or of the split helium load that the first race hid.

~~~text
tile_stack_aimv2_helium_llama1b.py: 45 modules, 1640 lines
Relative error of output 0 in the simulator: 3.684e-03
Relative error of output 1 in the simulator: 6.046e-03
Relative error of output 2 in the simulator: 7.651e-03
1 passed
~~~

The fix was run again with one part left out at a time (lines of the changed kernel):
- src/llama1b/qkv.py:14: needed; without it: E   concourse.bass_interp.WorkerRaceCondition: Worker process crashed during simulation: 1 (exit code 1), 2 (exit code 1), 3 (exit code 1), 4 (exit code 1), 7 (exit code 1), 8 (exit code 1)
- src/schedule.py:109: needed; without it: E   concourse.bass_interp.WorkerFailure: Worker process crashed during simulation: 1 (exit code 1), 2 (exit code 1), 3 (exit code 1), 4 (exit code 1), 5 (exit code 1), 6 (exit code 1), 7 (exit code 1)

## Why

The change put activate for slot 0 between l_enter.roots and l_qkv.tables. Gate 1 and spread both start at byte 4224 of HIDDEN1, and tables cleared spread on pool (qkv.py 14) without a wait of its own. The RaceCondition names that clear against the dve write of a_gate1 (mlp_up.py 47), instruction 144, with pool synchronized through 143. The kernel passed with both repairs. Without the take a WorkerRaceCondition came back; without the schedule line came a WorkerFailure whose printed text names no tile, so the account of yn[3] rests on the source.

In the source before and in the version that passed, pool waited, ahead of clearing spread, on a dve mark set at or after gate 1's last access, and a_fold.rows for slot 3 stood before send_first; the changed kernel had neither.

Read before the verdict: src/schedule.py:40-118, src/common/arena.py:1-80, src/llama1b/plan.py:1-72, src/aimv2/plan.py:1-78, src/llama1b/qkv.py:1-78, src/aimv2/mlp_up.py:1-80, src/common/lanes.py:1-60, src/common/norms.py:1-45, src/common/stream.py:1-40.
